# Will this change to a Trainium2 kernel pass its check?

The kernel runs 4 model parts in a row (eva02, gmlpl, whispd, pythia410) on the 8 cores of one Trainium2 chip. It is written with Tile and Bass and kept as a source tree under src/, which a build step joins into one file. The check builds it, runs it in the instruction-level simulator with the race detector on, and compares the outputs with a reference. The source before the change passes.

## The change

~~~diff
--- a/src/eva02/attention.py
+++ b/src/eva02/attention.py
@@ -101,15 +101,18 @@
         s.keep(t, w.mixt, p.wo)
         s.keep(u, w.part)
         return u
+    def begin(self, ready, freed):
+        self.freed = freed
+        wait(self.nc.tensor, ready)
+        for u in range(2):
+            self.scores(u)
+        for u in range(2):
+            self.maximum(u)
+            self.exponential(u)
+        self.ahead = True
     def run(self, rounds):
         for _ in range(rounds):
             r = self.round
-            if r == 0:
-                self.scores(0)
-                self.maximum(0)
-                self.exponential(0)
-                self.scores(1)
-                warm(self.env, self.s, self.k, 8)
             if r + 1 < self.n and not self.ahead:
                 self.maximum(r + 1)
                 self.exponential(r + 1)
--- a/src/eva02/front.py
+++ b/src/eva02/front.py
@@ -2,10 +2,11 @@
 from concourse.mybir import ActivationFunctionType as Act
 from src.common.norm import row_apply, row_stats
 from src.common.section import wait
+from src.common.warm import warm
 from src.eva02 import config as c
 ON_ACT = (1, 3, 5)
 HALF = c.TOKENS // 2
-def norm(env, s, p, beside):
+def norm(env, s, p):
     nc, out = env.nc, []
     for i in range(c.SLOTS):
         buf = p.ln1[i]
@@ -20,13 +21,20 @@
             s.keep(out[-1], buf.mv)
         else:
             out.append(row_apply(env, s, buf, p.xn[i][:], p.x[i][:], t))
-        if i in beside:
-            beside[i]()
     return out
 class Tables:
     def __init__(self, env, s, p, k):
         self.env, self.s, self.p, self.k = env, s, p, k
-        self.rows_turned = p.cols.turn_pe(env, k.ident, s)
+        nc = env.nc
+        pairs = p.rot[:].rearrange("p (e two) -> p e two", two=2)
+        ident = k.ident[:].rearrange("p (e two) -> p e two", two=2)
+        s.pool(nc.gpsimd.tensor_scalar(out=pairs[:, :, 0], in0=ident[:, :, 1], scalar1=-1.0, scalar2=None, op0=Alu.mult))
+        s.pool(nc.gpsimd.tensor_copy(pairs[:, :, 1], ident[:, :, 0]))
+        self.gains = s.pool(nc.gpsimd.tensor_copy(p.ga[:], p.ga16[:]))
+        s.keep(self.gains, p.ga16)
+        self.free = p.cols.turn(env, k.ident, s)
+        wait(nc.vector, self.free)
+        self.bq8 = s.dve(nc.vector.tensor_scalar(out=p.bq8[:], in0=p.cols("b_q"), scalar1=0.125, scalar2=None, op0=Alu.mult))
     def expand(self):
         nc, p, s = self.env.nc, self.p, self.s
         self.expanded = []
@@ -48,16 +56,6 @@
             wait(nc.vector, u)
             self.done = self.copied = s.dve(nc.vector.tensor_copy((p.cos, p.sin)[i][:], ps))
         s.keep(u, p.csx)
-    def columns(self):
-        nc, p, s = self.env.nc, self.p, self.s
-        s.keep(s.dve(nc.vector.tensor_copy(p.ga[:], p.ga16[:])), p.ga16)
-        ct = p.cols.turn_dve(self.env, s, self.rows_turned)
-        wait(nc.vector, ct)
-        self.bq8 = s.dve(nc.vector.tensor_scalar(out=p.bq8[:], in0=p.cols("b_q"), scalar1=0.125, scalar2=None, op0=Alu.mult))
-        pairs = p.rot[:].rearrange("p (e two) -> p e two", two=2)
-        ident = self.k.ident[:].rearrange("p (e two) -> p e two", two=2)
-        nc.vector.tensor_scalar_mul(pairs[:, :, 0], ident[:, :, 1], -1.0)
-        self.free = s.dve(nc.vector.tensor_copy(pairs[:, :, 1], ident[:, :, 0]))
 def turn(env, s, p, k, normed, tables):
     nc, a = env.nc, env.arena
     turned = [None] * c.KT
@@ -65,19 +63,21 @@
         tr = nc.tensor.transpose(a.bank16(kt, c.TOKENS)[:, i * 128:(i + 1) * 128], p.xn[i][:, kt::c.KT], k.ident[:])
         if i == c.SLOTS - 1:
             turned[kt] = s.pe(tr)
+    wait(nc.tensor, tables.free)
     for i in range(c.SLOTS):
         wait(nc.tensor, normed[i])
-        for kt in range(6):
+        for kt in range(c.KT - 1):
             block(kt, i)
-    wait(nc.tensor, tables.free)
-    for kt in (6, 7):
-        for i in range(c.SLOTS):
-            block(kt, i)
+        warm(env, s, k, 3 if i < c.SLOTS - 1 else 0)
+    for i in range(c.SLOTS):
+        block(c.KT - 1, i)
     ready = []
+    wait(nc.scalar, tables.gains)
+    wait(nc.vector, tables.gains)
     for kt in range(c.KT):
         ps, g, b = a.bank16(kt, c.TOKENS), p.ga[:, 0, kt:kt + 1], p.ga[:, 1, kt:kt + 1]
         if kt in ON_ACT:
-            wait(nc.scalar, turned[kt], tables.free)
+            wait(nc.scalar, turned[kt])
             ready.append(s.act(nc.scalar.activation(out=p.ht[:, kt, :], in_=ps, func=Act.Identity, scale=g, bias=b)))
         else:
             wait(nc.vector, turned[kt])
@@ -89,13 +89,15 @@
     nc, a = env.nc, env.arena
     ps, pq = a.pair(0, HALF), a.bank(2, w.n * 128)
     t0 = w.slots[0] * 128
+    wait(nc.tensor, ready[:2])
     for kt in range(c.KT):
-        wait(nc.tensor, ready[:3], ready[kt])
+        wait(nc.tensor, ready[kt])
         for h in range(2):
             mm = nc.tensor.matmul(ps[:, h, :], lhsT=p.wk[:, kt, :], rhs=p.ht[:, kt, h * HALF:(h + 1) * HALF], start=kt == 0, stop=kt == c.KT - 1)
         if kt == c.KT - 1:
             t = s.pe(mm)
-        mm = nc.tensor.matmul(pq, lhsT=p.wq[:, kt, :], rhs=p.ht[:, kt, t0:t0 + w.n * 128], start=kt == 0, stop=kt == c.KT - 1)
+        for j in (0, 1, 2) if kt == 2 else (kt,) if kt > 2 else ():
+            mm = nc.tensor.matmul(pq, lhsT=p.wq[:, j, :], rhs=p.ht[:, j, t0:t0 + w.n * 128], start=j == 0, stop=j == c.KT - 1)
     wait(nc.scalar, t)
     raw = s.act(nc.scalar.activation(out=p.raw[:].rearrange("p (h n) -> p h n", h=2), in_=ps, func=Act.Identity, bias=p.cols("b_k")))
     wait(nc.vector, s.pe(mm))
--- a/src/eva02/load.py
+++ b/src/eva02/load.py
@@ -6,9 +6,9 @@
     s, x = env.src, env.src("eva02_x")
     w = {n: [(t, t[:], s("eva02_w_" + n).rearrange("(p k) n -> p k n", p=128))] for t, n in ((p.wk, "k"), (p.wq, "q"), (p.wv, "v"))}
     tables = [(p.cs, p.cs[:, i], s("eva02_" + n).rearrange("(s p) e -> p s e", p=128)) for i, n in enumerate(("cos", "sin"))]
-    stream.load(*[[(p.x[i], p.x[i][:], x[tile * 128:(tile + 1) * 128, :])] for i, tile in enumerate(c.ORDER)], w["v"])
+    stream.load(*[[(p.x[i], p.x[i][:], x[tile * 128:(tile + 1) * 128, :])] for i, tile in enumerate(c.ORDER)], w["k"], w["q"], w["v"])
     gains = [(p.ga16, p.ga16[:, i], s("eva02_" + n).rearrange("(p k) -> p k", p=128)) for i, n in enumerate(("g_a", "b_a"))]
-    stream.load(gains, w["k"], w["q"], p.cols.loads(), tables, queue="act")
+    stream.load(gains, p.cols.loads(), tables, queue="act")
 def second(env, p, stream):
     s, me = env.src, env.rank_on(env.nc.sync)
     stream.load([(p.wo, p.wo[:], s("eva02_w_o"))], p.cols2.loads())
--- a/src/eva02/steps.py
+++ b/src/eva02/steps.py
@@ -5,31 +5,32 @@
 from src.common.warm import prime, warm
 from src.eva02 import config as c
 from src.eva02 import ffn, front, own
-def project(env, k, p):
+def project(env, k, p, pipe):
     pairs, a = env.arena.pairs, env.arena
     w, wb = p.w["a"], p.w["b"]
     with Section(env, "eva_front") as s:
         warm(env, s, k, 12)
         tabs = front.Tables(env, s, p, k)
-        normed = front.norm(env, s, p, {4: tabs.columns})
+        normed = front.norm(env, s, p)
         tabs.expand()
         ready = front.turn(env, s, p, k, normed, tabs)
         raw, qraw = front.keys_queries(env, s, p, w, ready)
         tabs.turn(ready)
         kr = front.Rotation(env, s, p, p.raw[:], p.kk[:], slice(0, c.TOKENS), a.pair(2, front.HALF), p.turnsin[0][:])
         qa = front.Rotation(env, s, p, w.raw[:], w.q[:], slice(0, 256), a.bank(3, 256), p.turnsin[1][:, :256])
-        qb = front.Rotation(env, s, p, wb.raw[:], wb.q[:], slice(256, 640), a.bank(1, 384), p.turnsin[0][:, :384])
+        qb = front.Rotation(env, s, p, wb.raw[:], wb.q[:], slice(256, 640), a.bank(5, 384), p.turnsin[0][:, :384])
         qa.swap(qraw, ready)
         kr.swap(raw, ready)
-        qbraw = front.queries(env, s, p, wb, 0, raw, None)
+        qbraw = front.queries(env, s, p, wb, 7, tabs.copied, None)
         kr.cosine(raw, tabs.done, on_pool=True)
         qa.cosine(qraw, tabs.done)
         qa.sine()
         kr.sine()
         qa.add()
         kr.add()
-        vdone = front.values(env, s, p, tabs.copied, ready)
-        qb.swap(qbraw)
+        pipe.use(s).begin([qa.done, kr.done], [raw, [qa.read, qraw]])
+        qb.swap(qbraw, kr.read)
+        vdone = front.values(env, s, p, [tabs.copied, qbraw], ready)
         qb.cosine(qbraw, tabs.done)
         qb.sine(kr.done)
         qb.add()
@@ -38,9 +39,9 @@
         s.keep(qb.done, wb.raw, wb.q)
         s.keep(s.now("pe"), p.ht, p.wk, p.wq, p.wv, p.rot, k.ident)
         s.keep(vdone, p.v, pairs[3], pairs[4])
-        s.keep([qb.read, qbraw], pairs[0])
+        s.keep(raw, pairs[0])
         s.keep([qa.read, qraw], pairs[1])
-        s.keep(kr.read, pairs[2])
+        s.keep([kr.read, qb.read], pairs[2])
         s.keep(qb.done, *p.turnsin, p.cos, p.sin, p.cols.cols)
         s.keep(vdone, p.cols.cols, p.bq8)
 def columns(env, k, *sets, warmers=0):
--- a/src/schedule.py
+++ b/src/schedule.py
@@ -41,7 +41,7 @@
     wload.mask(env, w)
     eload.second(env, e, stream)
     wload.source(env, w, stream)
-    eva.project(env, k, e)
+    eva.project(env, k, e, pipe)
     Source(env, w, k, env.fill)
     eload.third(env, e, stream)
     wload.ffn_weights(env, w, stream)
~~~

## Review

The change moves the first two score rounds into eva.project and reorders loads. This look at src/eva02/attention.py asks what state scores, maximum and exponential use, and which banks and semaphores they touch.

~~~text
$ cat -n src/eva02/attention.py | sed -n '1,80p'
1	from concourse.mybir import AluOpType as Alu
2	from concourse.mybir import ActivationFunctionType as Act
3	from src.common.env import AX
4	from src.common.section import wait
5	from src.common.warm import warm
6	from src.eva02 import config as c
7	HALF = c.TOKENS // 2
8	class Pipeline:
9	    def __init__(self, env, p, k, warmers=0):
10	        self.env, self.nc, self.p, self.k = env, env.nc, p, k
11	        self.warmers = warmers
12	        self.units = [(p.w[w], i, h) for w, slots in c.WAVES.items() for i in range(len(slots)) for h in range(c.HEADS)]
13	        self.n = len(self.units)
14	        self.round, self.turn, self.pair_of, self.ahead = 0, 0, [], False
15	        self.rows, self.last = [], False
16	    def use(self, s):
17	        self.s = s
18	        self.scored, self.top, self.expd, self.normed, self.turned, self.copied, self.valued = ({} for _ in range(7))
19	        self.mixed, self.freed = {}, [None, None]
20	        return self
21	    def take(self):
22	        pair, self.turn = self.turn % 2, self.turn + 1
23	        return pair, self.freed[pair]
24	    def give(self, pair, tick):
25	        self.freed[pair] = tick
26	    def scores(self, u):
27	        w, slot, h = self.units[u]
28	        nc, p, rows = self.nc, self.p, slice(64 * h, 64 * h + 64)
29	        pair, free = self.take()
30	        self.pair_of.append(pair)
31	        ps = self.env.arena.pair(pair, HALF)
32	        wait(nc.tensor, free)
33	        for i in range(2):
34	            mm = nc.tensor.matmul(ps[:, i, :], lhsT=w.q[rows, slot * 128:(slot + 1) * 128], rhs=p.kk[rows, i * HALF:(i + 1) * HALF], start=True, stop=True)
35	        t = self.scored[u] = self.s.pe(mm)
36	        self.s.keep(t, w.q, p.kk, self.env.arena.pairs[pair])
37	    def maximum(self, u):
38	        nc, p, pair = self.nc, self.p, self.pair_of[u]
39	        wait(nc.vector, self.scored.get(u), self.expd.get(u - 2))
40	        t = self.top[u] = self.s.dve(nc.vector.tensor_reduce(out=p.neg[u % 2][:], in_=self.env.arena.pair(pair, HALF), axis=AX.XY, op=Alu.max, negate=True))
41	        self.s.keep(t, p.neg[u % 2], self.env.arena.pairs[pair])
42	    def exponential(self, u):
43	        nc, p, pair, i = self.nc, self.p, self.pair_of[u], u % 2
44	        wait(nc.scalar, self.top.get(u), self.turned.get(u - 2))
45	        t = self.expd[u] = self.s.act(nc.scalar.activation(out=p.p[i][:].rearrange("p (i n) -> p i n", i=2), in_=self.env.arena.pair(pair, HALF), func=Act.Exp, bias=p.neg[i][:], accum_out=p.sum[i][:]))
46	        self.give(pair, t)
47	        self.s.keep(t, p.neg[i], p.p[i], p.sum[i], self.env.arena.pairs[pair])
48	    def normalize(self, u):
49	        nc, p, i = self.nc, self.p, u % 2
50	        wait(nc.vector, self.expd.get(u))
51	        wait(nc.vector, self.s.dve(nc.vector.reciprocal(p.sum[i][:], p.sum[i][:])))
52	        t = self.normed[u] = self.s.dve(nc.vector.tensor_scalar(out=p.p[i][:], in0=p.p[i][:], scalar1=p.sum[i][:], scalar2=None, op0=Alu.mult))
53	        self.s.keep(t, p.p[i], p.sum[i])
54	    def transpose(self, u):
55	        nc, p = self.nc, self.p
56	        pt = self.env.arena.bank16(4 + u % 2, c.TOKENS)
57	        wait(nc.tensor, self.normed.get(u), self.copied.get(u - 2))
58	        for j in range(c.SLOTS):
59	            mm = nc.tensor.transpose(pt[:, j * 128:(j + 1) * 128], p.p[u % 2][:, j * 128:(j + 1) * 128], self.k.ident[:])
60	        t = self.turned[u] = self.s.pe(mm)
61	        self.s.keep(t, p.p[u % 2], self.k.ident, self.env.arena.pairs[2])
62	    def copy(self, u):
63	        nc, p, i = self.nc, self.p, u % 2
64	        pt = self.env.arena.bank16(4 + i, c.TOKENS)
65	        if u % 3 == 0 or self.env.fill.left:
66	            wait(nc.vector, self.turned.get(u), self.valued.get(u - 2))
67	            t = self.s.dve(nc.vector.tensor_copy(p.pt[i][:], pt))
68	        else:
69	            wait(nc.scalar, self.turned.get(u), self.valued.get(u - 2))
70	            t = self.s.act(nc.scalar.copy(p.pt[i][:], pt))
71	        self.copied[u] = t
72	        self.s.keep(t, p.pt[i], self.env.arena.pairs[2])
73	    def values(self, u):
74	        w, slot, h = self.units[u]
75	        nc, p, rows = self.nc, self.p, slice(64 * h, 64 * h + 64)
76	        mix = self.env.arena.bank(6, 128)
77	        wait(nc.tensor, self.copied.get(u), self.mixed.get(u // 2 - 1), self.s.used.get(6))
78	        for j in range(c.SLOTS):
79	            mm = nc.tensor.matmul(mix[rows, :], lhsT=p.v[:, j, rows], rhs=p.pt[u % 2][:, j * 128:(j + 1) * 128], start=j == 0, stop=j == c.SLOTS - 1)
80	        t = self.valued[u] = self.s.pe(mm)
~~~

The lines printed show scores on bank pairs 0 and 1, maximum on nc.vector, exponential on nc.scalar, transpose in banks 4 and 5, and values in bank 6. This look asks how run orders a round and what ahead changes there.

~~~text
$ cat -n src/eva02/attention.py | sed -n '80,159p'
80	        t = self.valued[u] = self.s.pe(mm)
81	        self.s.keep(t, p.v, p.pt[u % 2], self.env.arena.pairs[3])
82	        if h == 1:
83	            wait(nc.scalar, t)
84	            t = self.mixed[u // 2] = self.s.act(nc.scalar.activation(out=w.mixt[:, slot * 128:(slot + 1) * 128], in_=mix, func=Act.Identity, bias=p.cols("b_v")))
85	            self.s.keep(t, w.mixt, p.cols.cols, self.env.arena.pairs[3])
86	            for half in range(2):
87	                self.rows.append(lambda s, bank, half=half: self.out(s, bank, w, slot, half, u // 2))
88	            if w.name == "a" or self.last:
89	                self.urge_rows()
90	    def urge_rows(self):
91	        while self.rows:
92	            self.env.fill.urge(self.rows.pop(0))
93	    def out(self, s, bank, w, slot, half, i):
94	        nc, p, ps, cols = self.nc, self.p, self.env.arena.bank(bank), slice(half * 512, half * 512 + 512)
95	        wait(nc.tensor, self.mixed.get(i) if s is self.s else None)
96	        t = s.pe(nc.tensor.matmul(ps, lhsT=w.mixt[:, slot * 128:(slot + 1) * 128], rhs=p.wo[:, cols], start=True, stop=True))
97	        yield
98	        on_dve = bank % 2 == 0
99	        wait(nc.vector if on_dve else nc.scalar, t)
100	        u = s.dve(nc.vector.tensor_copy(w.part[:, slot, cols], ps)) if on_dve else s.act(nc.scalar.copy(w.part[:, slot, cols], ps))
101	        s.keep(t, w.mixt, p.wo)
102	        s.keep(u, w.part)
103	        return u
104	    def run(self, rounds):
105	        for _ in range(rounds):
106	            r = self.round
107	            if r == 0:
108	                self.scores(0)
109	                self.maximum(0)
110	                self.exponential(0)
111	                self.scores(1)
112	                warm(self.env, self.s, self.k, 8)
113	            if r + 1 < self.n and not self.ahead:
114	                self.maximum(r + 1)
115	                self.exponential(r + 1)
116	            self.round, self.ahead = r + 1, False
117	            if r + 2 < self.n:
118	                self.scores(r + 2)
119	            self.env.fill.put(self.s) or warm(self.env, self.s, self.k, self.warmers)
120	            if r < self.n:
121	                self.normalize(r)
122	                self.transpose(r)
123	            if 0 <= r - 1 < self.n:
124	                self.copy(r - 1)
125	                self.values(r - 1)
126	    def turn_over(self):
127	        r, self.round = self.round, self.round + 1
128	        self.env.fill.put(self.s)
129	        self.copy(r - 1)
130	        self.values(r - 1)
131	        self.maximum(r + 1)
132	        self.scores(r + 2)
133	        self.env.fill.put(self.s, 2, (7, 6))
134	        warm(self.env, self.s, self.k, 4)
135	        self.exponential(r + 1)
136	        self.normalize(r)
137	        self.transpose(r)
138	    def finish(self):
139	        self.last = True
140	        self.urge_rows()
141	        self.run(self.n + 1 - self.round)
142	        self.env.fill.put(self.s, len(self.env.fill.first), (7, 6, 1, 0))
~~~

This look at src/eva02/steps.py asks what the sections are and where pipe is used.

~~~text
$ cat -n src/eva02/steps.py | sed -n '1,80p'
1	from concourse.mybir import ActivationFunctionType as Act
2	from src.common import shared_stats
3	from src.common.rows import turn_slots
4	from src.common.section import Section, wait
5	from src.common.warm import prime, warm
6	from src.eva02 import config as c
7	from src.eva02 import ffn, front, own
8	def project(env, k, p):
9	    pairs, a = env.arena.pairs, env.arena
10	    w, wb = p.w["a"], p.w["b"]
11	    with Section(env, "eva_front") as s:
12	        warm(env, s, k, 12)
13	        tabs = front.Tables(env, s, p, k)
14	        normed = front.norm(env, s, p, {4: tabs.columns})
15	        tabs.expand()
16	        ready = front.turn(env, s, p, k, normed, tabs)
17	        raw, qraw = front.keys_queries(env, s, p, w, ready)
18	        tabs.turn(ready)
19	        kr = front.Rotation(env, s, p, p.raw[:], p.kk[:], slice(0, c.TOKENS), a.pair(2, front.HALF), p.turnsin[0][:])
20	        qa = front.Rotation(env, s, p, w.raw[:], w.q[:], slice(0, 256), a.bank(3, 256), p.turnsin[1][:, :256])
21	        qb = front.Rotation(env, s, p, wb.raw[:], wb.q[:], slice(256, 640), a.bank(1, 384), p.turnsin[0][:, :384])
22	        qa.swap(qraw, ready)
23	        kr.swap(raw, ready)
24	        qbraw = front.queries(env, s, p, wb, 0, raw, None)
25	        kr.cosine(raw, tabs.done, on_pool=True)
26	        qa.cosine(qraw, tabs.done)
27	        qa.sine()
28	        kr.sine()
29	        qa.add()
30	        kr.add()
31	        vdone = front.values(env, s, p, tabs.copied, ready)
32	        qb.swap(qbraw)
33	        qb.cosine(qbraw, tabs.done)
34	        qb.sine(kr.done)
35	        qb.add()
36	        s.keep(kr.done, p.raw, p.kk)
37	        s.keep(qa.done, w.raw, w.q)
38	        s.keep(qb.done, wb.raw, wb.q)
39	        s.keep(s.now("pe"), p.ht, p.wk, p.wq, p.wv, p.rot, k.ident)
40	        s.keep(vdone, p.v, pairs[3], pairs[4])
41	        s.keep([qb.read, qbraw], pairs[0])
42	        s.keep([qa.read, qraw], pairs[1])
43	        s.keep(kr.read, pairs[2])
44	        s.keep(qb.done, *p.turnsin, p.cos, p.sin, p.cols.cols)
45	        s.keep(vdone, p.cols.cols, p.bq8)
46	def columns(env, k, *sets, warmers=0):
47	    with Section(env, "columns") as s:
48	        for cols in sets:
49	            t = cols.turn(env, k.ident, s)
50	            s.keep(t, cols.cols, *env.arena.homes([cols.bank]))
51	        s.used[7] = t
52	        warm(env, s, k, warmers)
53	def pieces(env, n, banks=(7, 6)):
54	    if n:
55	        with Section(env, "pieces") as s:
56	            env.fill.put(s, n, banks)
57	def attend(env, pipe, rounds=None, turn_over=False):
58	    with Section(env, "eva_attend") as s:
59	        pipe.use(s)
60	        pipe.run(rounds) if rounds else pipe.finish()
61	        if turn_over:
62	            pipe.turn_over()
63	def own_rows(env, k, p, pipe):
64	    pair = pipe.take()[0]
65	    with Section(env, "eva_own_a") as s:
66	        own.seed_attention(env, s, p, k, p.w["a"], pair)
67	        ticks = own.sum_attention(env, s, k, p.w["a"], pair)
68	        own.norm_attention(env, s, k, p.w["a"], pair, ticks, pipe.use(s))
69	def own_norm(env, k, p, wave, pair):
70	    with Section(env, f"eva_own_{wave}") as s:
71	        own.norm_attention(env, s, k, p.w[wave], pair, [None, None])
72	def low(env, p, wave):
73	    with Section(env, f"eva_low_{wave}") as s:
74	        own.low(env, s, p.w[wave])
75	def gate_slots(env, s, k, p, w, slots, pair_of=(0, 1, 0), extra=None, beside=None):
76	    pairs = env.arena.pairs
77	    g = ffn.Gate(env, s, p, k, w, {i: pair_of[i] for i in slots})
78	    ready = None
79	    if 0 in slots:
80	        ready = turn_slots(env, s, k, w.rows, w.ht, (4, 5, 6), p.cols2, "g_m", "b_m", (1, 3, 5), g.block, extra=extra)
~~~

The change reshapes the front section around keys, queries, values and rotation. This look at the first part of src/eva02/front.py asks which waits its functions take and which banks they write.

~~~text
$ cat -n src/eva02/front.py | sed -n '1,80p'
1	from concourse.mybir import AluOpType as Alu
2	from concourse.mybir import ActivationFunctionType as Act
3	from src.common.norm import row_apply, row_stats
4	from src.common.section import wait
5	from src.eva02 import config as c
6	ON_ACT = (1, 3, 5)
7	HALF = c.TOKENS // 2
8	def norm(env, s, p, beside):
9	    nc, out = env.nc, []
10	    for i in range(c.SLOTS):
11	        buf = p.ln1[i]
12	        t = row_stats(env, s, buf, p.x[i][:], c.EPS, busy=True)
13	        if i < c.SLOTS - 1:
14	            wait(nc.vector, buf.aggregated)
15	            u = s.dve(nc.vector.tensor_scalar(out=buf.mv[:, 0:1], in0=buf.mv[:, 0:1], scalar1=-1.0, scalar2=None, op0=Alu.mult))
16	            wait(nc.gpsimd, t, u)
17	            t = s.pool(nc.gpsimd.tensor_tensor(out=buf.mv[:, 0:1], in0=buf.mv[:, 0:1], in1=buf.mv[:, 1:2], op=Alu.mult))
18	            wait(nc.scalar, t)
19	            out.append(s.act(nc.scalar.activation(out=p.xn[i][:], in_=p.x[i][:], func=Act.Identity, scale=buf.mv[:, 1:2], bias=buf.mv[:, 0:1])))
20	            s.keep(out[-1], buf.mv)
21	        else:
22	            out.append(row_apply(env, s, buf, p.xn[i][:], p.x[i][:], t))
23	        if i in beside:
24	            beside[i]()
25	    return out
26	class Tables:
27	    def __init__(self, env, s, p, k):
28	        self.env, self.s, self.p, self.k = env, s, p, k
29	        self.rows_turned = p.cols.turn_pe(env, k.ident, s)
30	    def expand(self):
31	        nc, p, s = self.env.nc, self.p, self.s
32	        self.expanded = []
33	        for i in range(2):
34	            for two in range(2):
35	                dst = p.csx[:, i].rearrange("p s (h e two) -> p s h e two", h=c.HEADS, two=2)[:, :, :, :, two]
36	                src = p.cs[:, i].unsqueeze(2).to_broadcast([128, c.SLOTS, c.HEADS, 32])
37	                t = s.pool(nc.gpsimd.tensor_copy(dst, src))
38	            self.expanded.append(t)
39	        s.keep(t, p.cs)
40	    def turn(self, ready):
41	        nc, p, s = self.env.nc, self.p, self.s
42	        for i in range(2):
43	            ps = self.env.arena.bank16(6 + i, c.TOKENS)
44	            wait(nc.tensor, self.expanded[i], ready[6 + i])
45	            for j, tile in enumerate(c.ORDER):
46	                tr = nc.tensor.transpose(ps[:, j * 128:(j + 1) * 128], p.csx[:, i, tile, :], self.k.ident[:])
47	            u = s.pe(tr)
48	            wait(nc.vector, u)
49	            self.done = self.copied = s.dve(nc.vector.tensor_copy((p.cos, p.sin)[i][:], ps))
50	        s.keep(u, p.csx)
51	    def columns(self):
52	        nc, p, s = self.env.nc, self.p, self.s
53	        s.keep(s.dve(nc.vector.tensor_copy(p.ga[:], p.ga16[:])), p.ga16)
54	        ct = p.cols.turn_dve(self.env, s, self.rows_turned)
55	        wait(nc.vector, ct)
56	        self.bq8 = s.dve(nc.vector.tensor_scalar(out=p.bq8[:], in0=p.cols("b_q"), scalar1=0.125, scalar2=None, op0=Alu.mult))
57	        pairs = p.rot[:].rearrange("p (e two) -> p e two", two=2)
58	        ident = self.k.ident[:].rearrange("p (e two) -> p e two", two=2)
59	        nc.vector.tensor_scalar_mul(pairs[:, :, 0], ident[:, :, 1], -1.0)
60	        self.free = s.dve(nc.vector.tensor_copy(pairs[:, :, 1], ident[:, :, 0]))
61	def turn(env, s, p, k, normed, tables):
62	    nc, a = env.nc, env.arena
63	    turned = [None] * c.KT
64	    def block(kt, i):
65	        tr = nc.tensor.transpose(a.bank16(kt, c.TOKENS)[:, i * 128:(i + 1) * 128], p.xn[i][:, kt::c.KT], k.ident[:])
66	        if i == c.SLOTS - 1:
67	            turned[kt] = s.pe(tr)
68	    for i in range(c.SLOTS):
69	        wait(nc.tensor, normed[i])
70	        for kt in range(6):
71	            block(kt, i)
72	    wait(nc.tensor, tables.free)
73	    for kt in (6, 7):
74	        for i in range(c.SLOTS):
75	            block(kt, i)
76	    ready = []
77	    for kt in range(c.KT):
78	        ps, g, b = a.bank16(kt, c.TOKENS), p.ga[:, 0, kt:kt + 1], p.ga[:, 1, kt:kt + 1]
79	        if kt in ON_ACT:
80	            wait(nc.scalar, turned[kt], tables.free)
~~~

The first part of front.py showed turn writing one bank per kt, those of kt 6 and 7 after tables.free, with Tables.columns on nc.vector. This look asks what keys_queries, queries, values and Rotation wait on and which banks and buffers each one touches.

~~~text
$ cat -n src/eva02/front.py | sed -n '76,155p'
76	    ready = []
77	    for kt in range(c.KT):
78	        ps, g, b = a.bank16(kt, c.TOKENS), p.ga[:, 0, kt:kt + 1], p.ga[:, 1, kt:kt + 1]
79	        if kt in ON_ACT:
80	            wait(nc.scalar, turned[kt], tables.free)
81	            ready.append(s.act(nc.scalar.activation(out=p.ht[:, kt, :], in_=ps, func=Act.Identity, scale=g, bias=b)))
82	        else:
83	            wait(nc.vector, turned[kt])
84	            ready.append(s.dve(nc.vector.tensor_scalar(out=p.ht[:, kt, :], in0=ps, scalar1=g, scalar2=b, op0=Alu.mult, op1=Alu.add)))
85	    s.keep(turned[-1], *p.x, *p.xn)
86	    s.keep(ready, p.ga)
87	    return ready
88	def keys_queries(env, s, p, w, ready):
89	    nc, a = env.nc, env.arena
90	    ps, pq = a.pair(0, HALF), a.bank(2, w.n * 128)
91	    t0 = w.slots[0] * 128
92	    for kt in range(c.KT):
93	        wait(nc.tensor, ready[:3], ready[kt])
94	        for h in range(2):
95	            mm = nc.tensor.matmul(ps[:, h, :], lhsT=p.wk[:, kt, :], rhs=p.ht[:, kt, h * HALF:(h + 1) * HALF], start=kt == 0, stop=kt == c.KT - 1)
96	        if kt == c.KT - 1:
97	            t = s.pe(mm)
98	        mm = nc.tensor.matmul(pq, lhsT=p.wq[:, kt, :], rhs=p.ht[:, kt, t0:t0 + w.n * 128], start=kt == 0, stop=kt == c.KT - 1)
99	    wait(nc.scalar, t)
100	    raw = s.act(nc.scalar.activation(out=p.raw[:].rearrange("p (h n) -> p h n", h=2), in_=ps, func=Act.Identity, bias=p.cols("b_k")))
101	    wait(nc.vector, s.pe(mm))
102	    qraw = s.dve(nc.vector.tensor_scalar(out=w.raw[:], in0=pq, scalar1=p.cols("b_q"), scalar2=0.125, op0=Alu.add, op1=Alu.mult))
103	    return raw, qraw
104	class Rotation:
105	    def __init__(self, env, s, p, src, dst, cols, ps, tmp):
106	        self.env, self.s, self.p, self.src, self.dst, self.cols, self.ps, self.tmp = env, s, p, src, dst, cols, ps, tmp
107	        self.two = len(ps.shape) == 3
108	    def view(self, t):
109	        return t.rearrange("p (h n) -> p h n", h=2) if self.two else t
110	    def swap(self, raw, free=None):
111	        nc = self.env.nc
112	        wait(nc.tensor, raw, free)
113	        if self.two:
114	            for h in range(2):
115	                mm = nc.tensor.matmul(self.ps[:, h, :], lhsT=self.p.rot[:], rhs=self.src[:, h * HALF:(h + 1) * HALF], start=True, stop=True)
116	        else:
117	            mm = nc.tensor.matmul(self.ps, lhsT=self.p.rot[:], rhs=self.src, start=True, stop=True)
118	        self.swapped = self.s.pe(mm)
119	    def cosine(self, raw, tables, on_pool=False):
120	        nc = self.env.nc
121	        engine, mark = (nc.gpsimd, self.s.pool) if on_pool else (nc.vector, self.s.dve)
122	        wait(engine, raw, tables)
123	        self.first = mark(engine.tensor_tensor(out=self.dst, in0=self.src, in1=self.p.cos[:, self.cols], op=Alu.mult))
124	    def sine(self, before=None):
125	        nc = self.env.nc
126	        wait(nc.vector, self.swapped, before)
127	        self.read = self.s.dve(nc.vector.tensor_tensor(out=self.view(self.tmp), in0=self.ps, in1=self.view(self.p.sin[:, self.cols]), op=Alu.mult))
128	    def add(self):
129	        wait(self.env.nc.vector, self.first, self.read)
130	        self.done = self.s.dve(self.env.nc.vector.tensor_tensor(out=self.dst, in0=self.dst, in1=self.tmp, op=Alu.add))
131	        return self.done
132	def queries(env, s, p, w, bank, free, ready):
133	    nc = env.nc
134	    t0, n = w.slots[0] * 128, w.n * 128
135	    ps = env.arena.bank(bank, n)
136	    wait(nc.tensor, free, ready)
137	    for kt in range(c.KT):
138	        mm = nc.tensor.matmul(ps, lhsT=p.wq[:, kt, :], rhs=p.ht[:, kt, t0:t0 + n], start=kt == 0, stop=kt == c.KT - 1)
139	    wait(nc.scalar, s.pe(mm))
140	    return s.act(nc.scalar.activation(out=w.raw[:], in_=ps, func=Act.Identity, scale=0.125, bias=p.bq8[:]))
141	def values(env, s, p, free, ready):
142	    nc, a = env.nc, env.arena
143	    wait(nc.tensor, free, ready)
144	    for i in range(c.SLOTS):
145	        ps = a.bank(6 + i // 4, 512)[:, (i % 4) * 128:(i % 4 + 1) * 128]
146	        for kt in range(c.KT):
147	            mm = nc.tensor.matmul(ps, lhsT=p.ht[:, kt, i * 128:(i + 1) * 128], rhs=p.wv[:, kt, :], start=kt == 0, stop=kt == c.KT - 1)
148	        if i == 3:
149	            t = s.pe(mm)
150	    wait(nc.scalar, t)
151	    a1 = s.act(nc.scalar.copy(p.v[:, 0:4, :].rearrange("p i e -> p (i e)"), a.bank(6)))
152	    wait(nc.scalar, s.pe(mm))
153	    return s.act(nc.scalar.copy(p.v[:, 4, :], a.bank(7, 128)))
~~~

The lines of front.py showed the bank numbers. This look at section.py asks what wait, keep, pe, act, and the entry and exit of Section do.

~~~text
$ cat -n src/common/section.py | sed -n '1,75p'
1	from collections import namedtuple
2	Tick = namedtuple("Tick", "line n")
3	class Line:
4	    def __init__(self, tc, name, step=1):
5	        self.sem, self.step, self.n = tc.alloc_semaphore(name), step, 0
6	    def mark(self, inst):
7	        inst.then_inc(self.sem, self.step)
8	        self.n += self.step
9	        return Tick(self, self.n)
10	    @property
11	    def now(self):
12	        return Tick(self, self.n)
13	def flat(ticks):
14	    for t in ticks:
15	        if isinstance(t, (list, tuple)) and not isinstance(t, Tick):
16	            yield from flat(t)
17	        elif t is not None:
18	            yield t
19	def wait(engine, *ticks):
20	    top = {}
21	    for t in flat(ticks):
22	        if t.n > top.get(t.line, 0):
23	            top[t.line] = t.n
24	    for line, n in top.items():
25	        engine.wait_ge(line.sem, n)
26	class Section:
27	    def __init__(self, env, name):
28	        self.env, self.name, self.done = env, name, {}
29	        self.lines, self.kept, self.used, self.primed = env.lines, {}, {}, None
30	    def __enter__(self):
31	        for line in self.lines.values():
32	            line.n = 0
33	        self.guard = self.env.tc.tile_critical(name=self.name, done=self.done)
34	        self.guard.__enter__()
35	        return self
36	    def __exit__(self, *error):
37	        if error[0] is None:
38	            self.env.fill.settle(self)
39	            for (_, line), (tensor, n) in self.kept.items():
40	                self.done.setdefault((line.sem, n), []).append(tensor[:])
41	            for line in self.lines.values():
42	                if line.n:
43	                    self.done.setdefault((line.sem, line.n), [])
44	        return self.guard.__exit__(*error)
45	    def pe(self, inst):
46	        return self.lines["pe"].mark(inst)
47	    def act(self, inst):
48	        return self.lines["act"].mark(inst)
49	    def dve(self, inst):
50	        return self.lines["dve"].mark(inst)
51	    def pool(self, inst):
52	        return self.lines["pool"].mark(inst)
53	    def now(self, name):
54	        return self.lines[name].now
55	    def keep(self, ticks, *tensors):
56	        for tick in flat([ticks]):
57	            for tensor in tensors:
58	                key = tensor.name, tick.line
59	                if tick.n > self.kept.get(key, (None, 0))[1]:
60	                    self.kept[key] = tensor, tick.n
~~~

The arena places banks and pairs. This look at arena.py asks how bank, bank16, pair and homes map to PSUM.

~~~text
$ cat -n src/common/arena.py | sed -n '1,70p'
1	from concourse import mybir
2	BF16, F32, U8 = mybir.dt.bfloat16, mybir.dt.float32, mybir.dt.uint8
3	WIDTH = {BF16: 2, F32: 4, U8: 1}
4	BASE = 16512
5	TOP = 229312
6	HOME = (0, 0, 1, 1, 2, 2, 3, 4)
7	class Zone:
8	    def __init__(self, nc, name, start, end):
9	        self.nc, self.name, self.start, self.end, self.at, self.high = nc, name, start, end, start, start
10	    def take(self, name, shape, dtype=BF16):
11	        size = WIDTH[dtype]
12	        for n in shape[1:]:
13	            size *= n
14	        size = (size + 31) // 32 * 32
15	        assert self.at + size <= self.end, f"zone {self.name}: {name} needs {size} bytes, {self.end - self.at} left"
16	        tensor = self.nc.alloc_sbuf_tensor_at(name, list(shape), dtype, offset=self.at)
17	        self.at += size
18	        self.high = max(self.high, self.at)
19	        return tensor
20	    def rewind(self, to=None):
21	        self.at = self.start if to is None else to
22	class Arena:
23	    def __init__(self, nc, zones):
24	        self.nc = nc
25	        assert nc.sbuf_base <= BASE
26	        self.slab = nc.alloc_sbuf_tensor("arena", [128, TOP - nc.sbuf_base], U8)
27	        at, self.zones = BASE, {}
28	        for name, size in zones:
29	            self.zones[name] = Zone(nc, name, at, at + size)
30	            at += size
31	        assert at <= TOP, f"zones reach {at - TOP} bytes past the end"
32	        self.pairs = [nc.alloc_psum_tensor(f"banks{i}", [128, 1 + (i < 3), 512], F32) for i in range(5)]
33	    def __getitem__(self, name):
34	        return self.zones[name]
35	    def homes(self, banks):
36	        return [self.pairs[i] for i in sorted({HOME[b] for b in banks})]
37	    def bank(self, i, n=512, rows=128):
38	        return self.pairs[HOME[i]][:rows, i % 2 if i < 6 else 0, :n]
39	    def bank16(self, i, n=1024, rows=128):
40	        return self.pairs[HOME[i]][:].bitcast(BF16)[:rows, i % 2 if i < 6 else 0, :n]
41	    def pair(self, i, n=512, rows=128):
42	        return self.pairs[i][:rows, :, :n]
~~~

The changed turn calls warm between transposes. This look at warm.py asks which bank warm writes, and which bank used marks it sets or reads.

~~~text
$ cat -n src/common/warm.py | sed -n '1,60p'
1	from src.common.section import wait
2	BANK = 7
3	def warm(env, s, k, n):
4	    if not n:
5	        return None
6	    from_ident = k.ident[:].unsqueeze(1).to_broadcast([128, 4, 128])
7	    wait(env.nc.tensor, s.used.get(BANK))
8	    for _ in range(n):
9	        mm = env.nc.tensor.matmul(env.arena.bank(BANK), lhsT=k.ident[:], rhs=from_ident, start=True, stop=True)
10	    t = s.pe(mm)
11	    s.keep(t, k.ident, *env.arena.homes([BANK]))
12	    return t
13	def prime(env, s, k, func):
14	    wait(env.nc.scalar, s.primed)
15	    s.primed = s.act(env.nc.scalar.activation(out=k.prime[:], in_=k.ones[:, :1], func=func))
16	    s.keep(s.primed, k.prime, k.ones)
17	class Fill:
18	    def __init__(self, env):
19	        self.env, self.first, self.left, self.held = env, [], [], []
20	    def add(self, work, needs=False):
21	        self.left.append((work, needs))
22	    def urge(self, work):
23	        self.first.append((work, False))
24	    def put(self, s, n=1, banks=(BANK,), hold=False):
25	        found = bool(self.first or self.left)
26	        for i in range(min(n, len(self.first) + len(self.left))):
27	            bank = banks[i % len(banks)]
28	            work, needs = (self.first or self.left).pop(0)
29	            self.settle(s, None if needs else bank)
30	            wait(self.env.nc.tensor, *(s.used.values() if needs else [s.used.get(bank)]))
31	            body = work(s, bank)
32	            next(body)
33	            self.held.append((bank, body))
34	            if not hold:
35	                self.settle(s, bank)
36	        return found
37	    def settle(self, s, bank=None):
38	        for held in [h for h in self.held if bank in (None, h[0])]:
39	            self.held.remove(held)
40	            try:
41	                next(held[1])
42	            except StopIteration as stop:
43	                s.used[held[0]] = stop.value
44	                s.keep(stop.value, *self.env.arena.homes([held[0]]))
~~~

The change replaces turn_pe and turn_dve by turn for p.cols. This look asks where in src the column turn functions and their callers are.

~~~text
$ grep -rnE 'turn_pe|turn_dve|def turn\(|def clear|class Col|Columns\(|Cols\(|\.ga16|\.bq8|\.rot\b|"rot"|"ga"' src
src/gmlpl/plan.py:27:        self.cols = Columns(env, a["link"], "g", 6, vec)
src/gmlpl/pieces.py:15:    def turn(self, s, bank, kt):
src/common/columns.py:3:class Columns:
src/common/columns.py:13:    def clear(self, env):
src/common/columns.py:21:    def turn_pe(self, env, ident, s):
src/common/columns.py:25:    def turn_dve(self, env, s, turned):
src/common/columns.py:30:    def turn(self, env, ident, s):
src/common/columns.py:31:        return self.turn_dve(env, s, self.turn_pe(env, ident, s))
src/whispd/source.py:14:    def turn(self, s, bank, kt):
src/whispd/plan.py:42:        self.cols = Columns(env, a["side"], "w", 7, vec)
src/whispd/block.py:8:def turn(env, s, p, k, src, dst, banks, gain, bias, ready, free=None):
src/whispd/cross_attention.py:26:    def turn(h):
src/pythia410/plan.py:33:        self.cols = Columns(env, zone, "p", 6, vec)
src/pythia410/cache.py:25:def clear(env, p):
src/eva02/front.py:29:        self.rows_turned = p.cols.turn_pe(env, k.ident, s)
src/eva02/front.py:40:    def turn(self, ready):
src/eva02/front.py:53:        s.keep(s.dve(nc.vector.tensor_copy(p.ga[:], p.ga16[:])), p.ga16)
src/eva02/front.py:54:        ct = p.cols.turn_dve(self.env, s, self.rows_turned)
src/eva02/front.py:56:        self.bq8 = s.dve(nc.vector.tensor_scalar(out=p.bq8[:], in0=p.cols("b_q"), scalar1=0.125, scalar2=None, op0=Alu.mult))
src/eva02/front.py:57:        pairs = p.rot[:].rearrange("p (e two) -> p e two", two=2)
src/eva02/front.py:61:def turn(env, s, p, k, normed, tables):
src/eva02/front.py:115:                mm = nc.tensor.matmul(self.ps[:, h, :], lhsT=self.p.rot[:], rhs=self.src[:, h * HALF:(h + 1) * HALF], start=True, stop=True)
src/eva02/front.py:117:            mm = nc.tensor.matmul(self.ps, lhsT=self.p.rot[:], rhs=self.src, start=True, stop=True)
src/eva02/front.py:140:    return s.act(nc.scalar.activation(out=w.raw[:], in_=ps, func=Act.Identity, scale=0.125, bias=p.bq8[:]))
src/eva02/plan.py:15:        self.ga16 = t("e_ga16", [128, 2, c.KT])
src/eva02/plan.py:28:        self.cols2 = Columns(env, a["main"], "e2", 6, vec)
src/eva02/plan.py:33:        self.rot = t("e_rot", [128, 128])
src/eva02/plan.py:35:        self.bq8 = t("e_bq8", [128, 1], F32)
src/eva02/plan.py:44:        self.cols = Columns(env, a["main"], "e", 6, [(n, s("eva02_" + n), 128) for n in ("b_q", "b_k", "b_v")])
src/eva02/steps.py:39:        s.keep(s.now("pe"), p.ht, p.wk, p.wq, p.wv, p.rot, k.ident)
src/eva02/steps.py:45:        s.keep(vdone, p.cols.cols, p.bq8)
src/eva02/load.py:10:    gains = [(p.ga16, p.ga16[:, i], s("eva02_" + n).rearrange("(p k) -> p k", p=128)) for i, n in enumerate(("g_a", "b_a"))]
~~~

The warm lines showed bank 7 written by warm, and the grep showed Columns in columns.py, p.cols on bank 6, and ga16, rot and bq8 in src/eva02/plan.py. This look asks what turn_pe and turn_dve read, write and keep.

~~~text
$ cat -n src/common/columns.py | sed -n '1,45p'
1	from src.common.arena import BF16, F32
2	from src.common.section import wait
3	class Columns:
4	    def __init__(self, env, zone, prefix, bank, vectors):
5	        self.first, n, self.widths = {}, 0, {}
6	        for name, ap, width in vectors:
7	            self.first[name], self.widths[name] = n, width
8	            n += ap.shape[0] // width
9	        assert n <= 128
10	        self.rows = zone.take(f"{prefix}_rows", [n, 128], BF16)
11	        self.cols = zone.take(f"{prefix}_cols", [128, n], F32)
12	        self.n, self.bank, self.vectors = n, bank, vectors
13	    def clear(self, env):
14	        env.nc.vector.memset(self.rows[:], 0.0)
15	    def loads(self):
16	        out = []
17	        for name, ap, width in self.vectors:
18	            k, at = ap.shape[0] // width, self.first[name]
19	            out.append((self.rows, self.rows[at:at + k, :width], ap.rearrange("(k w) -> k w", w=width)))
20	        return out
21	    def turn_pe(self, env, ident, s):
22	        t = s.pe(env.nc.tensor.transpose(env.arena.bank16(self.bank, self.n), self.rows[:], ident[:self.n, :self.n]))
23	        s.keep(t, ident, self.rows)
24	        return t
25	    def turn_dve(self, env, s, turned):
26	        wait(env.nc.vector, turned)
27	        t = s.dve(env.nc.vector.tensor_copy(self.cols[:], env.arena.bank16(self.bank, self.n)))
28	        s.keep(t, self.cols)
29	        return t
30	    def turn(self, env, ident, s):
31	        return self.turn_dve(env, s, self.turn_pe(env, ident, s))
32	    def block(self, name, n):
33	        return self.cols[:, self.first[name]:self.first[name] + n]
34	    def __call__(self, name, j=0, rows=None):
35	        at = self.first[name] + j
36	        return self.cols[:rows or self.widths[name], at:at + 1]
~~~

Open hazards: waits at section borders, p.rot and p.ga now written on gpsimd, and banks 5 and 7. This look asks where docs describe tile_critical.

~~~text
$ grep -rnE 'tile_critical|critical' docs
(library or docs, not printed)
~~~

The grep pointed to 02-tile.md lines 118 to 155 for sections. This look asks where a section with done waits at entry and what releases its tiles.

~~~text
$ cat -n docs/trainium-docs/programming-models/02-tile.md | sed -n '76,155p'
(library or docs, not printed)
~~~

02-tile.md line 153 showed that with done= Tile holds an instruction of the body behind what was done before on its tensors, and makes code after the section, where it depends on how the body used a listed tile, wait until that tile's value is reached. This verdict asks whether the changed kernel passes.

## Verdict

1. The change moves score rounds 0 and 1 into eva_front, builds p.rot and p.ga on gpsimd, moves qb to bank 5 and its queries to bank 7, and reorders loads.
2. Before, tables.free on nc.vector covered p.ga, p.rot and bank 6. Now the gains tick follows both p.rot writes on the pool line; the scalar and vector engines wait for it, and PE gets it through ready before swap. PE waits for tables.free before bank 6.
3. Keys wait for ready[:2] (banks 0, 1); query matmuls start at kt 2, after ready[2].
4. Bank 7: queries wait for tabs.copied, values for qbraw. Bank 5: qb.swap waits for kr.read. turnsin[0]: qb.sine waits for kr.done.
5. begin waits for qa.done and kr.done; pair 0 waits for raw, pair 1 for qa.read and qraw. keep lists neg, p, sum and pairs, so attend's code that depends on those uses is held by Tile until the kept values are reached (02-tile.md 153), although use empties the tick maps. ahead skips round 1's repeat.
6. Queues: scalar runs raw, qbraw, both exponentials, value copies; PE runs queries, scores, qb.swap, values. No cycle appears.
7. Weightiest risk: the emptied ticks across the section border. It is closed by kept values. The race detector's treatment of same-engine PE writes to bank 7 was not read; the old bank 7 transposes stood behind tables.free, which comes after the opening warm, while the new warms between the transposes come after that wait, so that stays a small open risk.

Forecast: passes.

## The check

~~~text
tile_stack_eva02_gmlpl_whispd_pythia410.py: 50 modules, 2711 lines
Relative error of output 0 in the simulator: 5.331e-03
Relative error of output 1 in the simulator: 6.434e-03
Relative error of output 2 in the simulator: 7.829e-03
Relative error of output 3 in the simulator: 8.282e-03
1 passed
~~~

## What the pass rests on

The check passed on the changed kernel with four outputs under 1e-2 relative error, so the verdict held. In begin, the wait on ready orders PE behind qa.done and kr.done before scores(0) reads w.q and p.kk; scores itself waits only for the pair's freed tick. Does the run fail when that wait alone is taken away?

The line wait(self.nc.tensor, ready) in begin holds PE until kr.done and qa.done, the nc.vector adds that finish p.kk and w.q. Both tiles are written and read inside one section, and Tile leaves the order among the instructions of a section's body to the kernel (02-tile.md 118). Without it, scores(0) waits only for raw, which precedes the rotation, so PE can read p.kk while gpsimd and nc.vector still write it.

~~~diff
--- a/src/eva02/attention.py
+++ b/src/eva02/attention.py
@@ -103,7 +103,6 @@
         return u
     def begin(self, ready, freed):
         self.freed = freed
-        wait(self.nc.tensor, ready)
         for u in range(2):
             self.scores(u)
         for u in range(2):
~~~

The run should fail in eva_front at the matmul of scores in src/eva02/attention.py, likely with an uninitialized read of e_kk or e_q_a, otherwise with a RaceCondition between PE and nc.vector or gpsimd.

~~~text
tile_stack_eva02_gmlpl_whispd_pythia410.py: 50 modules, 2710 lines
E   concourse.bass_interp.WorkerRaceCondition: Worker process crashed during simulation: 1 (exit code 1), 2 (exit code 1), 3 (exit code 1), 4 (exit code 1), 5 (exit code 1), 6 (exit code 1), 7 (exit code 1), 8 (exit code 1)
E   Worker 1 raised bass_rust.RaceCondition: Single-core race (core 0)
E   READ(timed_kernel/e_kk_160) without proper synchronization with prior op WRITE(timed_kernel/e_kk_160) which is Pool instruction #32, but this READ is only synchronized with Pool instructions through #31.
E   Prior Instruction I-688 :  PL TensorTensor wait:S[line_dve]>=30 out=[dt.bfloat16@timed_kernel/e_kk_160_set:[[640, 128], [1, 640]]] in=[dt.bfloat16@timed_kernel/e_rawk_134_set:[[640, 128], [1, 640]], dt.bfloat16@timed_kernel/e_cos_155_set:[[640, 128], [1, 640]]] op=AluOpType.mult  update:S[line_pool]++1 layer=timed_kernel
E   Current Instruction I-701 :  PE Matmult wait:S[line_act]>=8 out=[dt.float32@banks0_set:[[1024, 128], [1, 320]]] in=[dt.bfloat16@timed_kernel/e_kk_160_set:[[640, 64], [1, 320]], dt.bfloat16@timed_kernel/e_q_a_176_set:[[256, 64], [1, 128]]] start_tensor_calc=True stop_tensor_calc=True tile_size=(64, 128) tile_position=(0, 0)  layer=timed_kernel
E   Prior WRITE AP: PhysicalAccessPattern(ap=[[640, 128], [1, 640]], offset=0, dtype=dt.bfloat16, dynamic_ap_info=None, memref='timed_kernel/e_kk_160', memsetref='timed_kernel/e_kk_160_set', shape_register=None, bass_ap=None)
E   Current READ AP: PhysicalAccessPattern(ap=[[640, 64], [1, 320]], offset=0, dtype=dt.bfloat16, dynamic_ap_info=None, memref='timed_kernel/e_kk_160', memsetref='timed_kernel/e_kk_160_set', shape_register=None, bass_ap=None)
E   Shadow view of prior WRITE:306
E   Shadow view of current READ:319
E   Prior Instruction Traceback:
E     File "test_sim_stack_eva02_gmlpl_whispd_pythia410.py", line 1161, in test_tile_stack_eva02_gmlpl_whispd_pythia410
E       _rtest()
E     File "test_sim_stack_eva02_gmlpl_whispd_pythia410.py", line 867, in test_tile_stack_eva02_gmlpl_whispd_pythia410
E       _ret = tile_stack_eva02_gmlpl_whispd_pythia410_kernel(tc, ins, outs)
E     File "src/main.py:9, in tile_stack_eva02_gmlpl_whispd_pythia410_kernel
E       schedule__run(tc, ins, outs)
E     File "src/schedule.py:174, in schedule__run
E       schedule__program(env, k, stream, e, g, w, q)
E     File "src/schedule.py:44, in schedule__program
E       eva02_steps__project(env, k, e, pipe)
E     File "src/eva02/steps.py:25, in eva02_steps__project
E       kr.cosine(raw, tabs.done, on_pool=True)
E     File "src/eva02/front.py:125, in cosine
E       self.first = mark(engine.tensor_tensor(out=self.dst, in0=self.src, in1=self.p.cos[:, self.cols], op=eva02_front__Alu.mult))
E   Current Instruction Traceback:
E     File "test_sim_stack_eva02_gmlpl_whispd_pythia410.py", line 1161, in test_tile_stack_eva02_gmlpl_whispd_pythia410
E       _rtest()
E     File "test_sim_stack_eva02_gmlpl_whispd_pythia410.py", line 867, in test_tile_stack_eva02_gmlpl_whispd_pythia410
E       _ret = tile_stack_eva02_gmlpl_whispd_pythia410_kernel(tc, ins, outs)
E     File "src/main.py:9, in tile_stack_eva02_gmlpl_whispd_pythia410_kernel
E       schedule__run(tc, ins, outs)
E     File "src/schedule.py:174, in schedule__run
E       schedule__program(env, k, stream, e, g, w, q)
E     File "src/schedule.py:44, in schedule__program
E       eva02_steps__project(env, k, e, pipe)
E     File "src/eva02/steps.py:31, in eva02_steps__project
E       pipe.use(s).begin([qa.done, kr.done], [raw, [qa.read, qraw]])
E     File "src/eva02/attention.py:107, in begin
E       self.scores(u)
E     File "src/eva02/attention.py:34, in scores
E       mm = nc.tensor.matmul(ps[:, i, :], lhsT=w.q[rows, slot * 128:(slot + 1) * 128], rhs=p.kk[rows, i * eva02_attention__HALF:(i + 1) * eva02_attention__HALF], start=True, stop=True)
E   caused by RuntimeError: in instruction I-701: OpDebugInfo(OpDebugInfoData { op_name: None, tensorizer_id: None, filename: Some("tile_stack_eva02_gmlpl_whispd_pythia410.py"), lineno: Some(371), bass_funcname: Some("eva02_attention__Pipeline.scores"), kernel_name: Some("test_tile_stack_eva02_gmlpl_whispd_pythia410:timed_kernel"), 
E   (The other workers' errors are in this exception's `raised`, and on stderr.)
1 failed
~~~

## Why

In the changed attention.py, begin makes PE wait for qa.done and kr.done before scores reads w.q and p.kk inside eva_front; kr.add, which gives kr.done, waits for kr.cosine on gpsimd. With begin's wait the check passed. Without it worker 1 raised a RaceCondition: the score matmul, waiting for line_act >= 8, read e_kk synchronized with Pool instructions only through #31, while kr.cosine's write is #32. The message does not show w.q racing, and the runs do not isolate the rest of the change, such as banks 5 and 7 or the kept values at the section border.

In both versions that passed, the scores' read of p.kk stood behind kr.done: before the change in a later section, with p.kk kept at kr.done, and afterwards through begin's wait; with that wait removed, the read raced.

Read before the verdict: src/eva02/attention.py:1-80, src/eva02/attention.py:80-159, src/eva02/steps.py:1-80, src/eva02/front.py:1-80, src/eva02/front.py:76-155, src/common/section.py:1-75, src/common/arena.py:1-70, src/common/warm.py:1-60, src/common/columns.py:1-45, docs/trainium-docs/programming-models/02-tile.md:76-155.
